# Will this change to a Trainium2 kernel pass its check?

The kernel runs 3 model parts in a row (swinl, vae, smol135) on the 8 cores of one Trainium2 chip. It is written with Tile and Bass and kept as a source tree under src/, which a build step joins into one file. The check builds it, runs it in the instruction-level simulator with the race detector on, and compares the outputs with a reference. The source before the change passes.

## The change

~~~diff
--- a/src/common/consts.py
+++ b/src/common/consts.py
@@ -60,10 +60,7 @@
     V.memset(m.c.rows1[:], 0.0)
     V.memset(m.s.v[64:128, 2, :], 0.0).then_inc(l.dve, 1)
 def late(m):
-    loads = [x for name, n in LATE for x in row(m, name, n)]
-    for _, out, src in loads:
-        m.nc.sync.dma_start(out=out, in_=src).then_inc(m.latesem, 16)
-    return 16 * len(loads)
+    return [x for name, n in LATE for x in row(m, name, n)]
 def columns(m, l, k, bank):
     n = (N_EARLY, N_LATE)[k]
     m.nc.tensor.transpose(out=m.bank[bank][:, 0:64].bitcast(BF16)[:, 0:n], in_=m.c.rows[k][:n, :], identity=m.c.eye[:n, :n]).then_inc(l.pe, 1)
--- a/src/common/stream.py
+++ b/src/common/stream.py
@@ -1,12 +1,15 @@
 RING = 10
 def rings(m):
     return [[m.tc.alloc_semaphore(f"stream{r}{k}") for k in range(RING)] for r in "ab"]
-def send(m, ring, loads, first=0):
-    q = m.nc.sync
-    for i, (_, out, src) in enumerate(loads, first):
+def send(m, ring, loads, first=0, small=(), sem=None):
+    q, each = m.nc.sync, -(-len(small) // max(len(loads), 1))
+    for n, (_, out, src) in enumerate(loads):
+        i = first + n
         if i >= RING:
             q.wait_ge(ring[i % RING], 16 * (i // RING))
         q.dma_start(out=out, in_=src).then_inc(ring[i % RING], 16)
+        for _, out, src in small[each * n : each * n + each]:
+            q.dma_start(out=out, in_=src).then_inc(sem, 16)
 def landed(engine, ring, i):
     engine.wait_ge(ring[i % RING], 16 * (i // RING + 1))
 def finished(ring, loads):
--- a/src/schedule.py
+++ b/src/schedule.py
@@ -28,20 +28,20 @@
         swinl_back.run(m)
         exchange.scatter(m, v.xs, s.xl, swinl_plan.pieces(), lambda: swinl_back.stats(m), v.st1, s.st1[:].rearrange("p k c s -> p (k c s)"))
         swinl_back.rows(m)
+        decode_prep.run(m)
         vae_blocks.first(m)
-        decode_prep.run(m)
         exchange.gather(m, v.st2, v.st2l[:], "R p f -> S p R f")
         vae_blocks.second(m)
         exchange.gather(m, v.st3, v.st3l[:], "R p f -> S p R f")
         vae_attn.normed(m)
         exchange.gather(m, v.ht[:].rearrange("p k (r t) -> p k r t", r=8), v.h[:], "R p k t -> S p k R t")
         vae_attn.queries(m)
-        exchange.collect(m, m.y0, lambda r: m.y0[160 * r : 160 * r + 160, :].rearrange("(s p) d -> p s d", p=80), s.yo[:80])
-        store(m, 0, m.y0, s.yo[:80], lambda t: t[0:160, :].rearrange("(s p) d -> p s d", p=80), 160)
         vae_attn.attend(m)
         exchange.gather(m, m.d.every, v.tail[:], "R p f -> S p R f")
         vae_attn.rows(m)
+        exchange.collect(m, m.y0, lambda r: m.y0[160 * r : 160 * r + 160, :].rearrange("(s p) d -> p s d", p=80), s.yo[:80])
         exchange.collect(m, m.y1, lambda r: m.y1[96 * r : 96 * r + 96, :], v.yo[:96, :])
+        store(m, 0, m.y0, s.yo[:80], lambda t: t[0:160, :].rearrange("(s p) d -> p s d", p=80), 160)
         store(m, 1, m.y1, v.yo[:96, :], lambda t: t[0:96, :], 96)
         decode_attn.run(m)
         exchange.gather(m, m.d.x1all, m.d.x1[:].rearrange("p f b -> p (f b)"), "R p f -> S p R f")
--- a/src/smol135/plan.py
+++ b/src/smol135/plan.py
@@ -1,13 +1,14 @@
 def cache(m, n):
     t, src = (m.d.kn if n == "k" else m.d.vn), m.ins[f"smol135_{n}_past"]
     return [(t, t[:, 3 * b : 3 * b + 3].rearrange("p h t d -> p h (t d)"), src[b, :, :, :].rearrange("h (p t) d -> p h (t d)", p=128)) for b in range(2)]
-def weights(m):
-    d, i = m.d, m.ins
-    out = []
-    for t, view, n in ((d.w3, d.w3[:, :, 0:576], "w_q"), (d.w3, d.w3[:, :, 576:768], "w_k"), (d.w3, d.w3[:, :, 768:960], "w_v"), (d.wg, d.wg[:], "w_gate"), (d.wu, d.wu[:], "w_up")):
+def weights(m, part):
+    d, i, out = m.d, m.ins, []
+    first = ((d.w3, d.w3[:, :, 0:576], "w_q"), (d.w3, d.w3[:, :, 576:768], "w_k"), (d.w3, d.w3[:, :, 768:960], "w_v"))
+    for t, view, n in (first, ((d.wg, d.wg[:], "w_gate"), (d.wu, d.wu[:], "w_up")))[part]:
         src = i["smol135_" + n]
         out += [(t, view[:, 0:4, :], src[0:512, :].rearrange("(k p) o -> p k o", p=128)), (t, view[0:64, 4, :], src[512:576, :])]
-    for c in range(2):
-        out += [(d.wo, d.wo[64 * c : 64 * c + 64, :, :], i["smol135_w_o"][:, :].rearrange("(h d) o -> d h o", d=64))]
-    return out + [(d.wd, d.wd[:96, :, :], i["smol135_w_down"][:, :].rearrange("(j p) o -> p j o", p=96))]
+    if part:
+        out += [(d.wo, d.wo[0:64, :, :], i["smol135_w_o"][:, :].rearrange("(h d) o -> d h o", d=64))]
+        out += [(d.wd, d.wd[:96, :, :], i["smol135_w_down"][:, :].rearrange("(j p) o -> p j o", p=96))]
+    return out
 
--- a/src/swinl/back.py
+++ b/src/swinl/back.py
@@ -13,7 +13,7 @@
         oproj.own_half(m, l)
         oproj.run(m, l, pe=1, dve=2)
         m.nc.sync.wait_ge(l.pe, 5)
-        loads = plan.rest(m) + vae_plan.weights(m) + decode_plan.cache(m, "k")
+        loads = plan.rest(m) + vae_plan.weights(m) + decode_plan.cache(m, "k") + decode_plan.cache(m, "v")
         stream.send(m, m.rings[1], loads)
         ln2.run(m, l, pe=1, act=0, dve=2)
         mlp.run(m, l, pe=7, act=7, dve=15)
--- a/src/swinl/front.py
+++ b/src/swinl/front.py
@@ -21,13 +21,13 @@
     with m.tc.tile_critical(name="swinl_front", done=done):
         first = plan.front(m)
         stream.send(m, m.rings[0], first)
-        nc.sync.wait_ge(l.dve, 3)
-        late = consts.late(m)
         m.pid_dve = nc.vector.snap(nc.vector.partition_id())
         m.half_dve = nc.vector.snap(m.pid_dve % 2)
         pid = nc.sync.snap(nc.sync.partition_id())
         second = plan.back(m, pid)
-        stream.send(m, m.rings[0], second, len(first))
+        late = consts.late(m)
+        nc.sync.wait_ge(l.dve, 3)
+        stream.send(m, m.rings[0], second, len(first), late, m.latesem)
         consts.load(m, l)
         ln1.run(m, l, pe=0, act=0, dve=3)
         nc.scalar.preload_act_table_set("natural_log_exp_and_others")
@@ -42,7 +42,7 @@
         for g in range(3):
             done[l.dve, at.dve + DVE[f"N{g}"]] = [s.mix[g][:]]
         done[m.vecsem, 16 * len(consts.EARLY)] = [c.rows[0][:]]
-        done[m.latesem, late] = [c.rows[1][:]]
+        done[m.latesem, 16 * len(late)] = [c.rows[1][:]]
         done[l.pool, pool] = whole([s.qz, s.qt, s.p])
         done[l.act, act] = whole([c.vec[0], c.eps, s.mv, s.rs, s.ht, s.kt, s.p, s.mx, s.pt, s.ln, s.rec, *m.bank])
         done[l.pe, pe] = whole([c.tab16, c.ones, s.h, s.ht, s.wq, s.wk, s.wv, *s.bias, s.qz, s.kt, s.v, s.p, s.pt, c.rows[0], *m.bank])
--- a/src/swinl/plan.py
+++ b/src/swinl/plan.py
@@ -13,7 +13,7 @@
     out = [(s.xo, s.xo[:80, :, :], i["swinl_x"][ds(half * OWN, OWN), :].rearrange("(s p) d -> p s d", p=80))]
     out += [(s.bo, s.bo[0:1, :], i["swinl_b_o"][:].rearrange("(o f) -> o f", o=1))]
     out += [(m.c.edge, m.c.edge[:], m.edges[ds(pid * 128, 128), :]), (m.c.sel, m.c.sel[:], m.halves[:, :]), (m.c.newmask, m.c.newmask[:2, :], m.newmask[:, :])]
-    out += [(s.wo, s.wo[:, 3 * k : 3 * k + 3, :], rows(i["swinl_w_o"][ds(at * 384, 384), :])) for k, at in enumerate((half, 1 - half))]
+    out = [(s.wo, s.wo[:, 3 * k : 3 * k + 3, :], rows(i["swinl_w_o"][ds(at * 384, 384), :])) for k, at in enumerate((half, 1 - half))] + out
     return out + [up(m, 0), down(m, 0), up(m, 1), down(m, 1), up(m, 2)]
 DOWN2, UP3, DOWN3 = 0, 1, 2
 def rest(m):
--- a/src/vae/attn.py
+++ b/src/vae/attn.py
@@ -1,9 +1,8 @@
-from src.common import norms, pipes, stream
+from src.common import norms, pipes
 from src.common.api import ALU, BF16, COPY, EXP, IDENT, X
 from src.common.consts import column
 from src.common.order import whole
 from src.smol135 import keys
-from src.smol135 import plan as decode_plan
 from src.vae.blocks import aggregate
 from src.vae.config import N, SCALE, TILES
 def normed(m):
@@ -59,8 +58,9 @@
         P.wait_ge(l.act, 3)
         for j, banks in ((0, (2, 3)), (1, (4, 5))):
             keys.flip(m, l, 4 + j, banks, pe=9 + 2 * j, act=4 + j, dve=6 + j)
+        V.tensor_copy(m.d.wo[64:128, :, :], m.d.wo[0:64, :, :]).then_inc(l.dve, 1)
         done[l.act, 6] = whole([v.qt, v.q2, m.d.kt, m.c.vec[1], *m.bank])
-        done[l.dve, 8] = whole([v.row, v.one, v.bk, v.qt, v.q2, m.d.kt, m.c.vec[1], *m.bank])
+        done[l.dve, 9] = whole([m.d.wo, v.row, v.one, v.bk, v.qt, v.q2, m.d.kt, m.c.vec[1], *m.bank])
         done[l.pe, 13] = whole([v.wq, v.wkt, v.h, v.qt, v.bk, m.d.kn, m.c.tab16, *m.bank])
 def scores(m, l):
     v, V, S, P = m.v, m.nc.vector, m.nc.scalar, m.nc.tensor
@@ -93,9 +93,6 @@
     v, l, V, S, P = m.v, m.lanes[0], m.nc.vector, m.nc.scalar, m.nc.tensor
     done = {}
     with m.tc.tile_critical(name="vae_attend", done=done):
-        loads = decode_plan.weights(m)
-        m.nc.sync.wait_ge(l.pe, 2)
-        stream.send(m, m.rings[1], loads)
         scores(m, l)
         rows_of_h(m, l, pe=2, act=2, dve=2)
         V.wait_ge(l.act, 2)
@@ -140,7 +137,6 @@
         V.wait_ge(l.dve, 16)
         V.tensor_copy(v.tail[:].rearrange("p (k t) -> p k t", k=4), v.yt[:, :, 80:96]).then_inc(l.dve, 1)
         S.preload_act_table_set("sqrt_and_others")
-        done |= stream.finished(m.rings[1], loads)
         done[l.act, 7] = whole([v.p, v.sm, v.mx, v.hn, v.ph, v.mix, m.c.vec[1], *m.bank])
         done[l.dve, 17] = whole([v.p, v.sm, v.mx, v.hn, v.pt, v.ph, v.mix, v.yt, v.tail, v.xin, m.c.vec[1], *m.bank])
         done[l.pe, 18] = whole([v.row, v.one, v.q2, v.ht, v.p, v.hn, v.pt, v.ph, v.wv, v.mix, v.wo, m.c.tab16, *m.bank])
--- a/src/vae/blocks.py
+++ b/src/vae/blocks.py
@@ -30,7 +30,7 @@
     v, l, V, S, P = m.v, m.lanes[1], m.nc.vector, m.nc.scalar, m.nc.tensor
     done = {}
     with m.tc.tile_critical(name="vae_first", done=done):
-        loads = decode_plan.cache(m, "v")
+        loads = decode_plan.weights(m, 0)
         m.nc.sync.wait_ge(l.dve, 13)
         stream.send(m, m.rings[0], loads)
         fold_keys(m, l)
@@ -66,6 +66,9 @@
     v, l, V, S, P = m.v, m.lanes[0], m.nc.vector, m.nc.scalar, m.nc.tensor
     done = {}
     with m.tc.tile_critical(name="vae_second", done=done):
+        loads = decode_plan.weights(m, 1)
+        m.nc.sync.wait_ge(l.dve, 11)
+        stream.send(m, m.rings[1], loads)
         aggregate(m, l, v.st2)
         norms.group_scale(m, l, 4, v.mv, "vae_g_r2", "vae_b_r2", v.ct[:], pe=0, act=0, dve=1)
         S.preload_act_table_set("silu_and_others")
@@ -90,6 +93,7 @@
         S.preload_act_table_set("sqrt_and_others")
         for j, banks in ((0, (0, 1)), (1, (2, 3))):
             keys.flip(m, l, 2 + j, banks, pe=6 + 2 * j, act=2 + j, dve=16 + j)
+        done |= stream.finished(m.rings[1], loads)
         done[l.act, 4] = whole([v.s2, v.sd, v.sc, v.sh, m.c.eps, m.d.kt, *m.bank])
         done[l.dve, 16] = whole([v.st3l])
         done[l.dve, 18] = whole([v.ct, v.st2, v.mv, v.d, v.sd, v.sc, v.sh, v.s2, v.xin, v.xs, m.d.kt, m.c.vec[1], m.c.edge, *m.bank])
~~~

## Review

The first question is in which order src/schedule.py runs its stages, since the change moves decode_prep, a collect and a store.

~~~text
$ cat -n src/schedule.py | sed -n '1,70p'
1	from contextlib import ExitStack
2	from concourse import mybir
3	from src.common import arena, consts, exchange, order, stream
4	from src.common.api import BF16, ds
5	from src.smol135 import attn as decode_attn
6	from src.smol135 import mlp as decode_mlp
7	from src.smol135 import prep as decode_prep
8	from src.swinl import back as swinl_back
9	from src.swinl import front as swinl_front
10	from src.swinl import plan as swinl_plan
11	from src.vae import attn as vae_attn
12	from src.vae import blocks as vae_blocks
13	class Machine:
14	    pass
15	def run(tc, ins, outs):
16	    with ExitStack() as stack:
17	        m = Machine()
18	        m.tc, m.nc, m.ins, m.outs = tc, tc.nc, ins, outs
19	        arena.draw(m, stack)
20	        m.lanes = [order.lanes(m, n) for n in "abc"]
21	        m.rings = stream.rings(m)
22	        consts.place(m)
23	        nc, s, v = m.nc, m.s, m.v
24	        m.y0, m.y1 = nc.dram_tensor("y0_all", [1280, 768], BF16), nc.dram_tensor("y1_all", [768, 512], BF16)
25	        nc.gpsimd.memset(v.xs[:], 0.0)
26	        swinl_front.run(m)
27	        exchange.swap(m, s.mixr, s.mix)
28	        swinl_back.run(m)
29	        exchange.scatter(m, v.xs, s.xl, swinl_plan.pieces(), lambda: swinl_back.stats(m), v.st1, s.st1[:].rearrange("p k c s -> p (k c s)"))
30	        swinl_back.rows(m)
31	        vae_blocks.first(m)
32	        decode_prep.run(m)
33	        exchange.gather(m, v.st2, v.st2l[:], "R p f -> S p R f")
34	        vae_blocks.second(m)
35	        exchange.gather(m, v.st3, v.st3l[:], "R p f -> S p R f")
36	        vae_attn.normed(m)
37	        exchange.gather(m, v.ht[:].rearrange("p k (r t) -> p k r t", r=8), v.h[:], "R p k t -> S p k R t")
38	        vae_attn.queries(m)
39	        exchange.collect(m, m.y0, lambda r: m.y0[160 * r : 160 * r + 160, :].rearrange("(s p) d -> p s d", p=80), s.yo[:80])
40	        store(m, 0, m.y0, s.yo[:80], lambda t: t[0:160, :].rearrange("(s p) d -> p s d", p=80), 160)
41	        vae_attn.attend(m)
42	        exchange.gather(m, m.d.every, v.tail[:], "R p f -> S p R f")
43	        vae_attn.rows(m)
44	        exchange.collect(m, m.y1, lambda r: m.y1[96 * r : 96 * r + 96, :], v.yo[:96, :])
45	        store(m, 1, m.y1, v.yo[:96, :], lambda t: t[0:96, :], 96)
46	        decode_attn.run(m)
47	        exchange.gather(m, m.d.x1all, m.d.x1[:].rearrange("p f b -> p (f b)"), "R p f -> S p R f")
48	        decode_mlp.share(m)
49	        exchange.gather(m, m.d.parts, m.d.part[:], "R p f -> S p R f")
50	        decode_mlp.total(m)
51	        nc.sync.dma_start(out=outs[2][:, :], in_=m.d.yo[:16, 0:576])
52	def store(m, n, there, mine, own, first):
53	    for arm in m.tc.SwitchCoreId([mybir.EngineType.SP], n=exchange.ARMS):
54	        if arm.logical % 8 == 0:
55	            m.nc.sync.dma_start(out=own(m.outs[n]), in_=mine)
56	            m.nc.sync.dma_start(out=m.outs[n][first:, :], in_=there[first:, :])
~~~

The schedule shows stages, with swinl output s.yo collected after vae_attn.queries before the change and after vae_attn.rows in the changed version. In which list is each tile placed?

~~~text
$ grep -rnE . src/common/arena.py
1:from types import SimpleNamespace
2:from src.common.api import BF16, F32, U8
3:SBUF_BYTES = 207 * 1024
4:B, F = BF16, F32
5:CONST = [
6:    ("c_tab32", F, 384), ("c_tab16", B, 256), ("c_ones", B, 128), ("c_ones32", F, 128), ("c_eps", F, 2),
7:    ("c_rows0", B, 128), ("c_vec0", F, 18), ("c_rows1", B, 128), ("c_vec1", F, 106), ("c_edge", F, 2), ("c_sel", F, 8), ("c_newmask", F, 36),
8:    ("v_xs", B, 100, 4), ("v_st1", F, 8, 48),
9:]
10:ATT = [
11:    ("s_x", B, 3, 768), ("s_h", B, 3, 768), ("s_ht", B, 6, 320), ("s_wq", B, 6, 384), ("s_wk", B, 6, 384), ("s_wv", B, 6, 384),
12:    ("s_bias0", B, 4, 576), ("s_bias1", B, 4, 576), ("s_bias2", B, 4, 576), ("s_bv", B, 384),
13:    ("s_qt", B, 3, 320), ("s_qz", B, 3, 4, 320), ("s_kt", B, 3, 320), ("s_v", B, 3, 384), ("s_p", B, 15, 384), ("s_mx", F, 32),
14:    ("s_pt", B, 4, 2, 1024), ("s_ln", F, 320), ("s_rec", F, 2, 320), ("s_st", F, 3, 2, 6), ("s_mv", F, 3, 2), ("s_rs", F, 6),
15:]
16:ATT_NEXT = [
17:    ("v_wc1", B, 3, 4, 512), ("v_wk", B, 4, 512), ("v_wkt", B, 4, 512), ("v_wc2", B, 3, 4, 512), ("v_wq", B, 4, 512), ("v_wv", B, 4, 512), ("v_wo", B, 4, 512),
18:    ("d_kn", B, 6, 11, 128), ("d_vn", B, 6, 11, 128),
19:]
20:BACK = [
21:    ("s_mix0", B, 2, 160), ("s_mix1", B, 2, 160), ("s_mix2", B, 2, 160), ("s_mixr0", B, 160), ("s_mixr1", B, 160), ("s_mixr2", B, 160),
22:    ("s_xl", B, 160, 4), ("s_xr", B, 160, 2), ("s_st1", F, 4, 2, 6), ("s_yo", B, 2, 768),
23:    ("s_st2", F, 2, 2, 6), ("s_mv2", F, 2, 2), ("s_rs2", F, 4), ("s_nb2", F, 2),
24:]
25:BACK_LOW = [
26:    ("s_mixo", B, 3, 160), ("s_wo", B, 6, 768), ("s_xo", B, 2, 768), ("s_bo", B, 768), ("s_h2", B, 2, 768), ("s_h2t", B, 6, 160), ("s_x1", B, 2, 2, 768), ("s_hid", B, 24, 160),
27:]
28:BACK_NEXT = [
29:    ("d_raw", B, 896), ("d_swap", B, 896), ("d_vnew", B, 3, 2, 64), ("d_sc", F, 12, 36), ("d_e", B, 12, 36), ("d_qa", F, 3, 18), ("d_qr", B, 2, 9, 2), ("d_kr", B, 3, 2),
30:    ("d_nx", F, 18), ("d_mx", F, 18), ("d_m18", F, 1), ("d_dg", F, 18), ("d_mb", F, 18), ("d_es", F, 18), ("d_rec", F, 18), ("d_rs2", F, 18, 2), ("d_un", F, 18, 2), ("d_mix", B, 2, 9),
31:    ("d_x", F, 5, 2), ("d_sq", B, 80), ("d_r", F, 32), ("d_t", F, 80), ("d_h", B, 80), ("d_every", B, 8, 64), ("d_x1", F, 5, 2), ("d_x1all", F, 8, 10),
32:    ("d_hid", B, 32), ("d_gs", F, 32), ("d_part", F, 80), ("d_parts", F, 8, 80), ("d_tot", F, 80), ("d_y2", B, 80), ("d_yo", B, 640), ("d_rt", F, 2, 2, 2),
33:]
34:MLPW = [(f"s_w{n}{c}", B, 6, 768) for c in range(4) for n in ("up", "dn")]
35:MLPW_NEXT = [
36:    ("d_kt", B, 6, 11, 128), ("d_wo", B, 9, 576), ("d_w3", B, 5, 960), ("d_wg", B, 5, 192), ("d_wu", B, 5, 192), ("d_wd", B, 2, 576),
37:    ("v_tmp", F, 4, 54), ("v_mv", F, 4, 2), ("v_d", F, 4), ("v_sd", F, 4), ("v_sc", F, 4), ("v_sh", F, 4), ("v_ct", F, 4), ("v_xin", F, 4, 96), ("v_s1", B, 4, 100), ("v_s2", B, 4, 98),
38:    ("v_st2l", F, 24), ("v_st2", F, 8, 24), ("v_st3l", F, 24), ("v_st3", F, 8, 24), ("v_h", B, 4, 96), ("v_ht", B, 4, 768), ("v_qt", B, 4, 96), ("v_q2", B, 4, 96),
39:    ("v_row", B, 96), ("v_bk", B, 4), ("v_hn", B, 6, 512), ("v_p", B, 768), ("v_mx", F, 4), ("v_sm", F, 4), ("v_one", B, 384), ("v_pt", B, 6, 96), ("v_ph", B, 4, 96),
40:    ("v_mix", B, 4, 96), ("v_yt", B, 4, 96), ("v_tail", B, 64), ("v_yo", B, 512),
(68 lines in all)
~~~

The lists put d_kn and d_vn in ATT_NEXT, d_kt, d_wo, d_w3, d_wg, d_wu and d_wd in MLPW_NEXT. How are the lists laid over one another, and do they carry byte offsets?

~~~text
$ cat -n src/common/arena.py | sed -n '34,68p'
34	MLPW = [(f"s_w{n}{c}", B, 6, 768) for c in range(4) for n in ("up", "dn")]
35	MLPW_NEXT = [
36	    ("d_kt", B, 6, 11, 128), ("d_wo", B, 9, 576), ("d_w3", B, 5, 960), ("d_wg", B, 5, 192), ("d_wu", B, 5, 192), ("d_wd", B, 2, 576),
37	    ("v_tmp", F, 4, 54), ("v_mv", F, 4, 2), ("v_d", F, 4), ("v_sd", F, 4), ("v_sc", F, 4), ("v_sh", F, 4), ("v_ct", F, 4), ("v_xin", F, 4, 96), ("v_s1", B, 4, 100), ("v_s2", B, 4, 98),
38	    ("v_st2l", F, 24), ("v_st2", F, 8, 24), ("v_st3l", F, 24), ("v_st3", F, 8, 24), ("v_h", B, 4, 96), ("v_ht", B, 4, 768), ("v_qt", B, 4, 96), ("v_q2", B, 4, 96),
39	    ("v_row", B, 96), ("v_bk", B, 4), ("v_hn", B, 6, 512), ("v_p", B, 768), ("v_mx", F, 4), ("v_sm", F, 4), ("v_one", B, 384), ("v_pt", B, 6, 96), ("v_ph", B, 4, 96),
40	    ("v_mix", B, 4, 96), ("v_yt", B, 4, 96), ("v_tail", B, 64), ("v_yo", B, 512),
41	]
42	STRETCHES = ((CONST,), (ATT, ATT_NEXT), (BACK + BACK_LOW,), (MLPW, MLPW_NEXT))
43	def size(entry):
44	    n = 4 if entry[1] == F32 else 2
45	    for d in entry[2:]:
46	        n *= d
47	    return -(-n // 32) * 32
48	def draw(m, stack):
49	    nc = m.nc
50	    stack.enter_context(nc.sbuf_tensor("arena", [128, SBUF_BYTES], U8))
51	    base = nc.sbuf_base - SBUF_BYTES
52	    for owner in "csvd":
53	        setattr(m, owner, SimpleNamespace())
54	    def lay(entries, at):
55	        for e in entries:
56	            t = nc.alloc_sbuf_tensor_at(e[0], [128, *e[2:]], e[1], offset=base + at)
57	            setattr(getattr(m, e[0][0]), e[0][2:], t)
58	            at += size(e)
59	        return at
60	    top = 0
61	    for uses in STRETCHES:
62	        low = top + sum(map(size, BACK)) if uses[0][0] is BACK[0] else None
63	        top = max([lay(u, top) for u in uses] + ([lay(BACK_NEXT, low)] if low else []))
64	        assert top <= SBUF_BYTES, (uses[0][0][0], top)
65	    m.bank = [nc.alloc_psum_tensor(f"bank{b}", [128, 512], F32) for b in range(8)]
66	    s = m.s
67	    s.bias, s.mix, s.mixr = ([getattr(s, f"{n}{g}") for g in range(3)] for n in ("bias", "mix", "mixr"))
68	    s.wup, s.wdn = ([getattr(s, f"w{n}{c}") for c in range(4)] for n in ("up", "dn"))
~~~

What does the swinl back stage hold on the sync queue, which waits stand ahead of its ring 1 loads, and what does its done table release?

~~~text
$ cat -n src/swinl/back.py | sed -n '1,34p'
1	from src.common import consts, stream
2	from src.common.order import whole
3	from src.smol135 import plan as decode_plan
4	from src.swinl import ln2, mlp, oproj, out, plan
5	from src.vae import plan as vae_plan
6	def run(m):
7	    s, l = m.s, m.lanes[1]
8	    done = {}
9	    with m.tc.tile_critical(name="swinl_back", done=done):
10	        consts.columns(m, l, 1, 7)
11	        m.nc.vector.wait_ge(l.pe, 1)
12	        consts.evacuate(m, l, 1, 7)
13	        oproj.own_half(m, l)
14	        oproj.run(m, l, pe=1, dve=2)
15	        m.nc.sync.wait_ge(l.pe, 5)
16	        loads = plan.rest(m) + vae_plan.weights(m) + decode_plan.cache(m, "k")
17	        stream.send(m, m.rings[1], loads)
18	        ln2.run(m, l, pe=1, act=0, dve=2)
19	        mlp.run(m, l, pe=7, act=7, dve=15)
20	        m.nc.scalar.preload_act_table_set("sqrt_and_others")
21	        out.residual_out(m, l, pe=31, act=31, dve=23)
22	        done |= stream.finished(m.rings[1], loads)
23	        done[l.act, 32] = whole([s.xl])
24	        done[l.act, 34] = whole([m.c.vec[1], m.c.eps, s.mv2, s.h2, s.rs2, s.nb2, s.h2t, s.hid, s.xr, *m.bank])
25	        done[l.dve, 26] = whole([m.c.vec[1], *s.mix, s.mixo, s.st2, s.mv2, s.rs2, s.nb2, s.h2, s.h2t, s.x1, s.xl, *m.bank])
26	        done[l.pe, 33] = whole([m.c.rows[1], m.c.tab16, m.c.ones, s.xo, s.bo, s.mixo, *s.mixr, s.wo, s.h2, s.h2t, *s.wup, *s.wdn, s.hid, s.x1, *m.bank])
27	def stats(m):
28	    s, l = m.s, m.lanes[2]
29	    with m.tc.tile_critical(name="swinl_stats", done={(l.dve, 1): whole([s.xl, s.st1])}):
30	        out.stats(m, l)
31	def rows(m):
32	    s, l = m.s, m.lanes[0]
33	    with m.tc.tile_critical(name="swinl_rows", done={(l.pe, 2): whole([s.xl, s.xr, m.c.tab16, *m.bank[:2]]), (l.dve, 1): whole([s.yo, m.bank[0]]), (l.act, 1): whole([s.yo, m.bank[1]])}):
34	        out.rows(m, l)
~~~

What does src/vae/blocks.py wait for before its loads on ring 0, and which counts on lane b and lane a guard the ones moved there?

~~~text
$ cat -n src/vae/blocks.py | sed -n '1,80p'
1	from src.common import norms, pipes, stream
2	from src.common.api import ALU, COPY, SILU
3	from src.common.consts import column
4	from src.common.order import whole
5	from src.smol135 import keys
6	from src.smol135 import plan as decode_plan
7	from src.vae.config import HALO, N, TILES, WIDE
8	FIRST, SECOND = (0, 1, 2, 3), (5, 6, 7, 4)
9	def aggregate(m, l, every):
10	    for k in range(TILES):
11	        i = m.nc.vector.bn_aggr(out=m.v.mv[:, k, :], in_=every[:, :, 6 * k : 6 * k + 6])
12	    i.then_inc(l.dve, 1)
13	def edges(m, l, t, n, act):
14	    V, w = m.nc.vector, t.shape[2]
15	    V.wait_ge(l.act, act)
16	    for a, side in ((0, 0), (w - n, 1)):
17	        i = V.tensor_scalar(out=t[:, :, a : a + n], in0=t[:, :, a : a + n], scalar1=m.c.edge[:, side : side + 1], scalar2=None, op0=ALU.mult)
18	    i.then_inc(l.dve, 1)
19	def fold_keys(m, l):
20	    v, V, S = m.v, m.nc.vector, m.nc.scalar
21	    for e in range(4):
22	        ps = pipes.flips(m, l, e, [v.wk[:, c, 128 * e : 128 * e + 128] for c in range(4)])
23	        if e % 2 == 0:
24	            V.wait_ge(l.pe, e + 1)
25	            V.tensor_copy(v.wkt[:, e, :], ps).then_inc(l.dve, 1)
26	        else:
27	            S.wait_ge(l.pe, e + 1)
28	            S.activation(out=v.wkt[:, e, :], in_=ps, func=COPY).then_inc(l.act, 1)
29	def first(m):
30	    v, l, V, S, P = m.v, m.lanes[1], m.nc.vector, m.nc.scalar, m.nc.tensor
31	    done = {}
32	    with m.tc.tile_critical(name="vae_first", done=done):
33	        loads = decode_plan.cache(m, "v")
34	        m.nc.sync.wait_ge(l.dve, 13)
35	        stream.send(m, m.rings[0], loads)
36	        fold_keys(m, l)
37	        V.tensor_tensor(out=v.ct[:], in0=column(m, "vae_b_c1c", n=4), in1=column(m, "vae_time", n=4), op=ALU.add)
38	        V.tensor_copy(v.tmp[:, :, 0:48].rearrange("p k (r s) -> p k r s", r=4), v.st1[:, 0:4, :].rearrange("p r (k s) -> p k r s", k=4))
39	        V.tensor_copy(v.tmp[:, :, 48:54], v.st1[:, 4, :].rearrange("p (k s) -> p k s", k=4)[:, :, 0:6]).then_inc(l.dve, 1)
40	        V.wait_ge(l.dve, 3)
41	        for k in range(TILES):
42	            i = V.bn_aggr(out=v.mv[:, k, :], in_=v.tmp[:, k, :])
43	        i.then_inc(l.dve, 1)
44	        norms.group_scale(m, l, 4, v.mv, "vae_g_r1", "vae_b_r1", None, pe=4, act=2, dve=4)
45	        S.preload_act_table_set("silu_and_others")
46	        S.wait_ge(l.dve, 12)
47	        for k in range(TILES):
48	            i = S.activation(out=v.s1[:, k, :], in_=v.xs[:, :, k], func=SILU, scale=v.sc[:, k : k + 1], bias=v.sh[:, k : k + 1])
49	        i.then_inc(l.act, 1)
50	        edges(m, l, v.s1, 2, act=4)
51	        P.wait_ge(l.dve, 13)
52	        pipes.conv(m, l, FIRST, v.wc1, v.s1, WIDE - 2)
53	        for k in range(TILES):
54	            V.wait_ge(l.pe, 7 + k)
55	            i = V.bn_stats(out=v.st2l[:, 6 * k : 6 * k + 6], in_=m.bank[FIRST[k]][:, 1 : 1 + N])
56	        i.then_inc(l.dve, 1)
57	        S.preload_act_table_set("sqrt_and_others")
58	        for j, banks in ((0, (5, 6)), (1, (7, 4))):
59	            keys.flip(m, l, j, banks, pe=10 + 2 * j, act=4 + j, dve=14 + j)
60	        done |= stream.finished(m.rings[0], loads)
61	        done[l.act, 6] = whole([v.wkt, v.s1, v.sd, v.sc, v.sh, v.xs, m.c.eps, m.d.kt, *m.bank])
62	        done[l.dve, 14] = whole([v.st2l])
63	        done[l.dve, 16] = whole([v.wkt, v.ct, v.tmp, v.st1, v.mv, v.d, v.sd, v.sc, v.sh, v.s1, m.d.kt, m.c.vec[1], m.c.edge, *m.bank])
64	        done[l.pe, 14] = whole([v.wk, v.wc1, v.mv, v.d, v.s1, m.d.kn, m.c.tab16, m.c.tab32, *m.bank])
65	def second(m):
66	    v, l, V, S, P = m.v, m.lanes[0], m.nc.vector, m.nc.scalar, m.nc.tensor
67	    done = {}
68	    with m.tc.tile_critical(name="vae_second", done=done):
69	        aggregate(m, l, v.st2)
70	        norms.group_scale(m, l, 4, v.mv, "vae_g_r2", "vae_b_r2", v.ct[:], pe=0, act=0, dve=1)
71	        S.preload_act_table_set("silu_and_others")
72	        S.wait_ge(l.dve, 10)
73	        for k in range(TILES):
74	            i = S.activation(out=v.s2[:, k, :], in_=m.bank[FIRST[k]][:, 0 : WIDE - 2], func=SILU, scale=v.sc[:, k : k + 1], bias=v.sh[:, k : k + 1])
75	        i.then_inc(l.act, 1)
76	        edges(m, l, v.s2, 1, act=2)
77	        P.wait_ge(l.dve, 11)
78	        pipes.conv(m, l, SECOND, v.wc2, v.s2, N)
79	        def residual(k):
80	            V.wait_ge(l.pe, 3 + k)
~~~

What does the swinl front stage order ahead of the late constants?

~~~text
$ cat -n src/swinl/front.py | sed -n '1,49p'
1	from src.common import consts, stream
2	from src.common.order import Lanes, whole
3	from src.swinl import attn, ln1, plan, qkv
4	from src.swinl.config import ACT, ACT_ORDER, DVE, DVE_ORDER, PAIRS, PE, PE_ORDER
5	def steps(m, l, at):
6	    one = {"S": attn.scores, "M": attn.maximum, "X": attn.exp, "O": attn.mix, "L": attn.log, "R": attn.reciprocal, "N": attn.divide}
7	    two = {"T": (attn.flip, 0), "U": (attn.flip, 1), "E": (attn.evacuate, 0), "F": (attn.evacuate, 1)}
8	    for name in (*PE_ORDER, *DVE_ORDER, *ACT_ORDER):
9	        kind, n = name[0], int(name[1:])
10	        if kind in one:
11	            one[kind](m, l, n, at)
12	        elif kind in two:
13	            two[kind][0](m, l, n, at, two[kind][1])
14	        else:
15	            (qkv.project if kind in "KQV" else qkv.evacuate)(m, l, name, at)
16	    for p in range(PAIRS):
17	        qkv.spread(m, l, p, at)
18	def run(m):
19	    nc, c, s, l = m.nc, m.c, m.s, m.lanes[0]
20	    done = {}
21	    with m.tc.tile_critical(name="swinl_front", done=done):
22	        first = plan.front(m)
23	        stream.send(m, m.rings[0], first)
24	        nc.sync.wait_ge(l.dve, 3)
25	        late = consts.late(m)
26	        m.pid_dve = nc.vector.snap(nc.vector.partition_id())
27	        m.half_dve = nc.vector.snap(m.pid_dve % 2)
28	        pid = nc.sync.snap(nc.sync.partition_id())
29	        second = plan.back(m, pid)
30	        stream.send(m, m.rings[0], second, len(first))
31	        consts.load(m, l)
32	        ln1.run(m, l, pe=0, act=0, dve=3)
33	        nc.scalar.preload_act_table_set("natural_log_exp_and_others")
34	        at = Lanes(pe=7, act=6, dve=20, pool=2)
35	        nc.vector.wait_ge(m.rings[0][plan.TABLES], 16)
36	        nc.vector.tensor_copy(c.tab16[:, 128:256], c.tab32[:, 128:256]).then_inc(l.dve, 1)
37	        at = at._replace(dve=at.dve + 1)
38	        steps(m, l, at)
39	        nc.scalar.preload_act_table_set("sqrt_and_others")
40	        pe, act, dve, pool = at.pe + len(PE), at.act + len(ACT), at.dve + len(DVE), at.pool + PAIRS
41	        done |= stream.finished(m.rings[0], first + second)
42	        for g in range(3):
43	            done[l.dve, at.dve + DVE[f"N{g}"]] = [s.mix[g][:]]
44	        done[m.vecsem, 16 * len(consts.EARLY)] = [c.rows[0][:]]
45	        done[m.latesem, late] = [c.rows[1][:]]
46	        done[l.pool, pool] = whole([s.qz, s.qt, s.p])
47	        done[l.act, act] = whole([c.vec[0], c.eps, s.mv, s.rs, s.ht, s.kt, s.p, s.mx, s.pt, s.ln, s.rec, *m.bank])
48	        done[l.pe, pe] = whole([c.tab16, c.ones, s.h, s.ht, s.wq, s.wk, s.wv, *s.bias, s.qz, s.kt, s.v, s.p, s.pt, c.rows[0], *m.bank])
49	        done[l.dve, dve] = done.get((l.dve, dve), []) + whole([c.tab16, c.tab32, c.ones, c.ones32, c.eps, c.vec[0], s.bo, c.rows1, s.x, s.h, s.st, s.mv, s.rs, s.ht, s.qt, s.v, s.bv, s.mx, s.pt, s.rec, *m.bank])
~~~

Which loads do the plans of src/swinl/plan.py return, in which order, and into which tiles, so that ring indices can be counted?

~~~text
$ cat -n src/swinl/plan.py | sed -n '1,34p'
1	from src.common.api import dram, ds
2	from src.swinl.config import OWN, TILES
3	X0, EYE, WQ, WK, TABLES, BIAS0, WV, BV = 0, 3, 4, 5, 6, 7, 8, 9
4	def front(m):
5	    s, c, i = m.s, m.c, m.ins
6	    bias = lambda g: (s.bias[g], s.bias[g][:], dram(i["swinl_pos_bias"], 896 + 4 * g * 2559, [[1, 128], [2559, 4], [1, 576]]))
7	    out = [(s.x, s.x[:p, t, :], i["swinl_x"][128 * t : 128 * t + p, :]) for t, p in TILES]
8	    out += [(c.tab32, c.tab32[:, 0:128], m.tables[:, 0:128]), (s.wq, s.wq[:], rows(i["swinl_w_q"])), (s.wk, s.wk[:], rows(i["swinl_w_k"]))]
9	    out += [(c.tab32, c.tab32[:, 128:384], m.tables[:, 128:384]), bias(0), (s.wv, s.wv[:], rows(i["swinl_w_v"]))]
10	    return out + [(s.bv, s.bv[:], dram(i["swinl_b_v"], 0, [[0, 128], [1, 384]])), bias(1), bias(2)]
11	def back(m, pid):
12	    s, i, half = m.s, m.ins, pid % 2
13	    out = [(s.xo, s.xo[:80, :, :], i["swinl_x"][ds(half * OWN, OWN), :].rearrange("(s p) d -> p s d", p=80))]
14	    out += [(s.bo, s.bo[0:1, :], i["swinl_b_o"][:].rearrange("(o f) -> o f", o=1))]
15	    out += [(m.c.edge, m.c.edge[:], m.edges[ds(pid * 128, 128), :]), (m.c.sel, m.c.sel[:], m.halves[:, :]), (m.c.newmask, m.c.newmask[:2, :], m.newmask[:, :])]
16	    out += [(s.wo, s.wo[:, 3 * k : 3 * k + 3, :], rows(i["swinl_w_o"][ds(at * 384, 384), :])) for k, at in enumerate((half, 1 - half))]
17	    return out + [up(m, 0), down(m, 0), up(m, 1), down(m, 1), up(m, 2)]
18	DOWN2, UP3, DOWN3 = 0, 1, 2
19	def rest(m):
20	    return [down(m, 2), up(m, 3), down(m, 3)]
21	def up(m, c):
22	    return m.s.wup[c], m.s.wup[c][:], rows(m.ins["swinl_w_up"][:, 768 * c : 768 * c + 768])
23	def down(m, c):
24	    return m.s.wdn[c], m.s.wdn[c][:], rows(m.ins["swinl_w_down"][768 * c : 768 * c + 768, :])
25	def rows(view):
26	    return view.rearrange("(f p) c -> p f c", p=128)
27	def pieces():
28	    spans = [[(c, max(160 * c, 96 * r - 2), min(160 * c + 160, 96 * r + 98, 768)) for c in range(8)] for r in range(8)]
29	    spans = [[x for x in row if x[1] < x[2]] for row in spans]
30	    out = [[] for _ in range(8)]
31	    for r, row in enumerate(spans):
32	        for c, a, b in row:
33	            out[c].append((r, a - 160 * c, a - 96 * r + 2, b - a, 16 // len(row)))
34	    return out
~~~

What do the constants do in src/common/consts.py with rows1, and how many early and late rows are there?

~~~text
$ cat -n src/common/consts.py | sed -n '1,75p'
1	import numpy as np
2	from src.common.api import BF16, dram
3	EARLY = [("swinl_g_a", 6), ("swinl_b_a", 6), ("swinl_b_q", 3), ("swinl_b_k", 3)]
4	LATE = [
5	    ("swinl_g_m", 6), ("swinl_b_m", 6), ("swinl_b_up", 24), ("swinl_b_down", 6),
6	    ("vae_g_r1", 4), ("vae_b_r1", 4), ("vae_b_c1c", 4), ("vae_time", 4), ("vae_g_r2", 4), ("vae_b_r2", 4), ("vae_b_c2c", 4),
7	    ("vae_g_at", 4), ("vae_b_at", 4), ("vae_b_q", 4), ("vae_b_k", 4), ("vae_b_v", 4), ("vae_b_o", 4),
8	    ("smol135_g_a", 5), ("smol135_g_m", 5), ("smol135_cos", 1), ("smol135_sin", 1),
9	]
10	N_EARLY, N_LATE = sum(n for _, n in EARLY), sum(n for _, n in LATE)
11	DVE, POOL = 3, 2
12	def place(m):
13	    nc = m.nc
14	    eye = np.eye(128, dtype=np.float32)
15	    group = np.kron(np.eye(8, dtype=np.float32), np.full((16, 16), 1.0 / 16, np.float32))
16	    m.tables = nc.inline_tensor(np.concatenate([eye, eye[::-1], group], axis=1), name="tables")
17	    edge = np.ones((8, 128, 2), np.float32)
18	    edge[0, :, 0] = edge[7, :, 1] = 0.0
19	    m.edges = nc.inline_tensor(edge.reshape(1024, 2), name="edges")
20	    half = np.repeat(np.eye(2, dtype=np.float32), 64, axis=0)
21	    sign = np.where(np.arange(128) % 64 < 32, -1.0, 1.0).astype(np.float32)[:, None]
22	    m.halves = nc.inline_tensor(np.concatenate([half, half / 8, half * sign, half * sign / 8], axis=1), name="halves")
23	    col = np.arange(36)
24	    mask = np.where((col[None, :] // 18 == np.arange(2)[:, None]) & (col[None, :] % 2 == 0), 0.0, -1e30).astype(np.float32)
25	    m.newmask = nc.inline_tensor(mask, name="newmask")
26	    c = m.c
27	    c.eye, c.flip, c.eye32, c.group = c.tab16[:, 0:128], c.tab16[:, 128:256], c.tab32[:, 0:128], c.tab32[:, 256:384]
28	    c.rows, c.vec = [c.rows0, c.rows1], [c.vec0, c.vec1]
29	    m.col = {}
30	    for k, names in enumerate((EARLY, LATE)):
31	        at = 0
32	        for name, n in names:
33	            m.col[name] = k, at
34	            at += n
35	    m.vecsem, m.latesem = m.tc.alloc_semaphore("vectors"), m.tc.alloc_semaphore("late_vectors")
36	def row(m, name, n):
37	    (k, at), src = m.col[name], m.ins[name]
38	    t = m.c.rows[k]
39	    if n == 1:
40	        return [(t, t[at : at + 1, :], dram(src, 0, [[0, 1], [0, 4], [1, 32]]))]
41	    flat = src[:] if len(src.shape) == 1 else src[0, :]
42	    whole = src.shape[-1] // 128
43	    out = [(t, t[at : at + whole, :], flat[0 : 128 * whole].rearrange("(r f) -> r f", f=128))]
44	    if whole < n:
45	        out += [(t, t[at + whole : at + n, 0:64], flat[128 * whole :].rearrange("(r f) -> r f", f=64))]
46	    return out
47	def load(m, l):
48	    nc, V, P = m.nc, m.nc.vector, m.nc.tensor
49	    for name, n in EARLY:
50	        ((_, out, src),) = row(m, name, n)
51	        nc.scalar.dma_start(out=out, in_=src).then_inc(m.vecsem, 16)
52	    nc.scalar.preload_act_table_set("sqrt_and_others")
53	    nc.gpsimd.memset(m.s.qz[:], 0.0).then_inc(l.pool, 1)
54	    nc.gpsimd.memset(m.s.p[:, :, 320:384], 0.0).then_inc(l.pool, 1)
55	    V.memset(m.c.ones[:], 1.0).then_inc(l.dve, 1)
56	    V.memset(m.c.ones32[:], 1.0).then_inc(l.dve, 1)
57	    V.memset(m.c.eps[:, 0:1], 1e-5)
58	    V.memset(m.c.eps[:, 1:2], 1e-6)
59	    V.memset(m.s.bo[:], 0.0)
60	    V.memset(m.c.rows1[:], 0.0)
61	    V.memset(m.s.v[64:128, 2, :], 0.0).then_inc(l.dve, 1)
62	def late(m):
63	    loads = [x for name, n in LATE for x in row(m, name, n)]
64	    for _, out, src in loads:
65	        m.nc.sync.dma_start(out=out, in_=src).then_inc(m.latesem, 16)
66	    return 16 * len(loads)
67	def columns(m, l, k, bank):
68	    n = (N_EARLY, N_LATE)[k]
69	    m.nc.tensor.transpose(out=m.bank[bank][:, 0:64].bitcast(BF16)[:, 0:n], in_=m.c.rows[k][:n, :], identity=m.c.eye[:n, :n]).then_inc(l.pe, 1)
70	def evacuate(m, l, k, bank):
71	    n = (N_EARLY, N_LATE)[k]
72	    m.nc.vector.tensor_copy(m.c.vec[k][:], m.bank[bank][:, 0:64].bitcast(BF16)[:, 0:n]).then_inc(l.dve, 1)
73	def column(m, name, f=0, n=1):
74	    k, at = m.col[name]
75	    return m.c.vec[k][:, at + f : at + f + n]
~~~

The front stage sends 12 first loads and 12 second loads on a ring of 10 semaphores, by the plan lines if TILES holds three entries. What does finished record per semaphore when loads exceed the ring?

~~~text
$ cat -n src/common/stream.py | sed -n '1,16p'
1	RING = 10
2	def rings(m):
3	    return [[m.tc.alloc_semaphore(f"stream{r}{k}") for k in range(RING)] for r in "ab"]
4	def send(m, ring, loads, first=0):
5	    q = m.nc.sync
6	    for i, (_, out, src) in enumerate(loads, first):
7	        if i >= RING:
8	            q.wait_ge(ring[i % RING], 16 * (i // RING))
9	        q.dma_start(out=out, in_=src).then_inc(ring[i % RING], 16)
10	def landed(engine, ring, i):
11	    engine.wait_ge(ring[i % RING], 16 * (i // RING + 1))
12	def finished(ring, loads):
13	    done = {}
14	    for i, (t, _, _) in enumerate(loads):
15	        done.setdefault((ring[i % RING], 16 * (i // RING + 1)), []).append(t[:])
16	    return done
~~~

What does queries of src/vae/attn.py do on lanes and banks, where the new copy on the vector engine is placed?

~~~text
$ cat -n src/vae/attn.py | sed -n '8,66p'
8	from src.vae.config import N, SCALE, TILES
9	def normed(m):
10	    v, l, V, S = m.v, m.lanes[1], m.nc.vector, m.nc.scalar
11	    done = {}
12	    with m.tc.tile_critical(name="vae_normed", done=done):
13	        aggregate(m, l, v.st3)
14	        norms.group_scale(m, l, 0, v.mv, "vae_g_at", "vae_b_at", None, pe=0, act=0, dve=1)
15	        S.preload_act_table_set("exp_and_others")
16	        V.wait_ge(l.dve, 9)
17	        S.wait_ge(l.dve, 9)
18	        for k in range(TILES):
19	            sc, sh = v.sc[:, k : k + 1], v.sh[:, k : k + 1]
20	            if k < 2:
21	                V.tensor_scalar(out=v.h[:, k, :], in0=v.xin[:, k, :], scalar1=sc, scalar2=sh, op0=ALU.mult, op1=ALU.add).then_inc(l.dve, 1)
22	            else:
23	                S.activation(out=v.h[:, k, :], in_=v.xin[:, k, :], func=IDENT, scale=sc, bias=sh).then_inc(l.act, 1)
24	        done[l.act, 3] = whole([v.h, v.xin, v.sd, v.sc, v.sh, m.c.eps])
25	        done[l.dve, 11] = whole([v.h, v.xin, v.st3, v.mv, v.d, v.sd, v.sc, v.sh, m.c.vec[1], m.bank[0]])
26	        done[l.pe, 2] = whole([v.mv, v.d, m.c.tab32, m.bank[0]])
27	def queries(m):
28	    v, l, V, S, P = m.v, m.lanes[2], m.nc.vector, m.nc.scalar, m.nc.tensor
29	    done = {}
30	    with m.tc.tile_critical(name="vae_queries", done=done):
31	        V.memset(v.row[:], 0.0)
32	        V.memset(v.one[:], 1.0)
33	        V.tensor_copy(v.bk[:], column(m, "vae_b_k", n=4)).then_inc(l.dve, 1)
34	        pipes.dense(m, l, (1, 2, 3, 4), v.wq, v.h, N)
35	        for o in range(TILES):
36	            ps, b = m.bank[1 + o][:, 0:N], column(m, "vae_b_q", o)
37	            if o % 2 == 0:
38	                S.wait_ge(l.pe, o + 1)
39	                S.activation(out=v.qt[:, o, :], in_=ps, func=IDENT, bias=b).then_inc(l.act, 1)
40	            else:
41	                V.wait_ge(l.pe, o + 1)
42	                V.tensor_scalar(out=v.qt[:, o, :], in0=ps, scalar1=b, scalar2=None, op0=ALU.add).then_inc(l.dve, 1)
43	        P.wait_ge(l.act, 2)
44	        P.wait_ge(l.dve, 3)
45	        pipes.dense(m, l, (5, 6, 7, 0), v.wkt, v.qt, N)
46	        for e in range(TILES):
47	            i = P.matmul(m.bank[1][0:1, 0:N], lhsT=v.bk[:, e : e + 1], rhs=v.qt[:, e, :], start=e == 0, stop=e == TILES - 1)
48	        i.then_inc(l.pe, 1)
49	        for o in range(TILES):
50	            ps = m.bank[(5, 6, 7, 0)[o]][:, 0:N]
51	            if o % 2 == 0:
52	                S.wait_ge(l.pe, 5 + o)
53	                S.activation(out=v.q2[:, o, :], in_=ps, func=COPY, scale=SCALE).then_inc(l.act, 1)
54	            else:
55	                V.wait_ge(l.pe, 5 + o)
56	                V.tensor_scalar(out=v.q2[:, o, :], in0=ps, scalar1=SCALE, scalar2=None, op0=ALU.mult).then_inc(l.dve, 1)
57	        V.wait_ge(l.pe, 9)
58	        V.tensor_scalar(out=v.row[0:1, :], in0=m.bank[1][0:1, 0:N], scalar1=SCALE, scalar2=None, op0=ALU.mult).then_inc(l.dve, 1)
59	        P.wait_ge(l.act, 3)
60	        for j, banks in ((0, (2, 3)), (1, (4, 5))):
61	            keys.flip(m, l, 4 + j, banks, pe=9 + 2 * j, act=4 + j, dve=6 + j)
62	        done[l.act, 6] = whole([v.qt, v.q2, m.d.kt, m.c.vec[1], *m.bank])
63	        done[l.dve, 8] = whole([v.row, v.one, v.bk, v.qt, v.q2, m.d.kt, m.c.vec[1], *m.bank])
64	        done[l.pe, 13] = whole([v.wq, v.wkt, v.h, v.qt, v.bk, m.d.kn, m.c.tab16, *m.bank])
65	def scores(m, l):
66	    v, V, S, P = m.v, m.nc.vector, m.nc.scalar, m.nc.tensor
~~~

How many loads does src/vae/plan.py return, which decides whether ring 1 wraps past ten semaphores?

~~~text
$ grep -rnE . src/vae/plan.py
1:def weights(m):
2:    v, i = m.v, m.ins
3:    rows = lambda n: i["vae_w_" + n][:, :].rearrange("(k p) o -> p k o", p=128)
4:    conv = lambda t, n: (t, t[:].rearrange("p j k o -> p (j k) o"), i["vae_w_" + n][:, :, :].rearrange("j (k p) o -> p (j k) o", p=128))
5:    out = [conv(v.wc1, "c1"), (v.wk, v.wk[:], rows("k")), conv(v.wc2, "c2")]
6:    return out + [(t, t[:], rows(n)) for t, n in ((v.wq, "q"), (v.wv, "v"), (v.wo, "o"))]
~~~

In src/smol135/attn.py, how does the output product read both halves of d.wo?

~~~text
$ cat -n src/smol135/attn.py | sed -n '98,147p'
98	    d, V, P = m.d, m.nc.vector, m.nc.tensor
99	    for t in range(BLOCKS + 1):
100	        if t % 6 == 0:
101	            P.wait_ge(l.act, act + 1 + t // 6)
102	        if t == BLOCKS:
103	            P.wait_ge(l.dve, dve + 1)
104	            P.matmul(m.bank[4][:, 32:50], lhsT=m.c.ones32[:], rhs=d.es[:], start=True, stop=True).then_inc(l.pe, 1)
105	        for j in range(PAIRS):
106	            lhs = d.vn[:, j, t, :] if t < BLOCKS else d.vnew[:, j % 3, :, :].rearrange("p c i -> p (c i)")
107	            i = P.matmul(m.bank[3][:, COLS * j : COLS * j + COLS], lhsT=lhs, rhs=d.e[:, t, COLS * j : COLS * j + COLS], start=t + j == 0, stop=t == BLOCKS, skip_group_check=True)
108	    i.then_inc(l.pe, 1)
109	    V.wait_ge(l.act, act + 2)
110	    V.tensor_reduce(out=d.es[:], in_=d.e[:].rearrange("p t (j c) -> p j t c", c=2), axis=XY, op=ALU.add).then_inc(l.dve, 1)
111	    V.wait_ge(l.pe, pe + 1)
112	    V.reciprocal(d.rec[:], m.bank[4][:, 32:50]).then_inc(l.dve, 1)
113	    V.wait_ge(l.dve, dve + 2)
114	    V.tensor_tensor(out=d.rs2[:], in0=d.rec[:].unsqueeze(2).broadcast_to([128, 18, 2]), in1=m.c.sel[:, 0:2].unsqueeze(1).broadcast_to([128, 18, 2]), op=ALU.mult).then_inc(l.dve, 1)
115	    V.wait_ge(l.pe, pe + 2)
116	    V.wait_ge(l.dve, dve + 3)
117	    V.tensor_tensor(out=d.un[:], in0=m.bank[3][:, 0:36].rearrange("p (j c) -> p j c", c=2), in1=d.rs2[:], op=ALU.mult).then_inc(l.dve, 1)
118	    V.wait_ge(l.dve, dve + 4)
119	    V.tensor_tensor(out=d.mix[:].rearrange("p b h -> p (b h)"), in0=d.un[:, :, 0], in1=d.un[:, :, 1], op=ALU.add).then_inc(l.dve, 1)
120	def out(m, l, pe, dve):
121	    d, V, P = m.d, m.nc.vector, m.nc.tensor
122	    P.wait_ge(l.dve, dve)
123	    for f in range(FEATS):
124	        n = 128 if f < 4 else 64
125	        for h in range(HEADS):
126	            i = P.matmul(m.bank[5][:n, 2 * f : 2 * f + 2], lhsT=d.wo[:, h, 128 * f : 128 * f + n], rhs=d.mix[:, :, h], start=h == 0, stop=h == HEADS - 1)
127	    i.then_inc(l.pe, 1)
128	    V.wait_ge(l.pe, pe + 1)
129	    V.tensor_tensor(out=d.x1[:, 0:4, :].rearrange("p f b -> p (f b)"), in0=m.bank[5][:, 0:8], in1=d.x[:, 0:4, :].rearrange("p f b -> p (f b)"), op=ALU.add)
130	    V.tensor_tensor(out=d.x1[:64, 4, :], in0=m.bank[5][:64, 8:10], in1=d.x[:64, 4, :], op=ALU.add).then_inc(l.dve, 1)
131	def run(m):
132	    d, l = m.d, m.lanes[2]
133	    done = {}
134	    with m.tc.tile_critical(name="decode_attn", done=done):
135	        tokens(m, l)
136	        as4 = lambda t: t.rearrange("p (r f b) -> p r f b", r=1, b=2)
137	        rms.run(m, l, 0, d.x[:].unsqueeze(1), "smol135_g_a", as4(d.h[:, 0:10]), pe=0, act=0, dve=2)
138	        m.nc.scalar.preload_act_table_set("exp_and_others")
139	        project(m, l, pe=1, act=1, dve=6)
140	        rope(m, l, pe=4, act=3, dve=11)
141	        scores(m, l, pe=6, dve=17)
142	        softmax(m, l, pe=8, act=3, dve=21)
143	        mix(m, l, pe=10, act=3, dve=26)
144	        out(m, l, pe=12, dve=31)
145	        done[l.act, 5] = whole([d.r, m.c.eps, m.bank[0], d.raw, d.sc, d.e, m.bank[1], m.bank[2]])
146	        done[l.dve, 32] = whole([d.every, d.x, d.sq, d.t, d.r, d.h, m.c.vec[1], d.raw, d.swap, d.vnew, d.qa, d.rt, d.qr, d.kr, d.sc, m.c.newmask, d.nx, d.mx, d.m18, d.dg, d.mb, m.c.tab32, d.e, d.es, d.rec, d.rs2, m.c.sel, d.un, d.mix, d.x1, *m.bank])
147	        done[l.pe, 13] = whole([m.c.ones, m.c.ones32, d.sq, d.h, d.w3, d.raw, d.swap, m.c.tab16, d.kr, d.qr, d.kt, d.mx, m.c.tab32, d.dg, d.es, d.vn, d.vnew, d.e, d.wo, d.mix, *m.bank])
~~~

The last lines show that the output product reads both halves of d.wo. What does the check of the changed kernel return?

## Verdict

1. The change sends d.vn in swinl_back, d.w3 in vae_first, d.wg, d.wu, d.wo and d.wd in vae_second, interleaves late vectors, and moves decode_prep and the y0 collect.
2. d.vn lies at 61952 to 78848 of the ATT stretch, over s_p, s_mx and s_pt. Front lists s.pt and s.mx at final counts (front.py 46 to 49); Tile orders aliases on those.
3. The decode weights lie over s_wup and s_wdn. back.py line 26 lists these at pe 33, so the earlier loads wait for the MLP.
4. Ring 1 in back carries 3 + 6 + 2 + 2 = 13 loads; loads 10 to 12 wait for 16 on semaphores 0 to 2, and finished lists 32. Ring 1 in second has 6 loads, ring 0 in first has 6.
5. The sync wait of 11 in second is met by edges; nothing on that path needs the later loads.
6. The late vectors make 23 loads, 2 per second load, 24 places. The wait of dve 3 still follows the rows1 memset.
7. d.wo[64:128] is now a vector copy in queries: count 8 + 1 = 9, listed; Tile adds the wait for the ring and releases decode_attn. Both halves were the same source before.
8. The heaviest risk is the partition-shifting copy; this is open but likely harmless. The kernel likely passes.

Forecast: passes.

## The check

~~~text
tile_stack_swinl_vae_smol135.py: 32 modules, 1390 lines
Relative error of output 0 in the simulator: 3.998e-03
Relative error of output 1 in the simulator: 4.599e-03
Relative error of output 2 in the simulator: 5.481e-03
1 passed
~~~

## What the pass rests on

The check passed with relative errors of 3.998e-03, 4.599e-03 and 5.481e-03, so the partition-shifting copy runs correctly. The wait of dve 3 in front, around which the change rearranges the sync queue, is taken away next. Does the race detector report the rows1 or s.bo writes?

The changed front stage sends s.wo, s.xo, s.bo and the late vectors on the sync queue in one interleaved stream. Its guard against the vector engine's memsets of s.bo and rows1 in consts.load is the sync wait for the third vector increment, which the change moved below the reading of the partition id. Tile adds no waits between the instructions of one section body, and the ring waits count DMAs. Without the wait, the DMA writes of s.bo and rows1 and the memsets of the same bytes are unordered, so the detector should report a data race.

~~~diff
--- a/src/swinl/front.py
+++ b/src/swinl/front.py
@@ -26,7 +26,6 @@
         pid = nc.sync.snap(nc.sync.partition_id())
         second = plan.back(m, pid)
         late = consts.late(m)
-        nc.sync.wait_ge(l.dve, 3)
         stream.send(m, m.rings[0], second, len(first), late, m.latesem)
         consts.load(m, l)
         ln1.run(m, l, pe=0, act=0, dve=3)
~~~

Data race: the race detector should stop the run with a RaceCondition between a sync DMA write of rows1 or s.bo and the vector engine's memset of the same tile in swinl_front.

~~~text
tile_stack_swinl_vae_smol135.py: 32 modules, 1389 lines
E   concourse.bass_interp.WorkerRaceCondition: Worker process crashed during simulation: 1 (exit code 1), 2 (exit code 1), 3 (exit code 1), 4 (exit code 1), 5 (exit code 1), 6 (exit code 1), 7 (exit code 1), 8 (exit code 1)
E   Worker 1 raised bass_rust.RaceCondition: Single-core race (core 0)
E   WRITE(timed_kernel/c_rows1_101) without proper synchronization with prior op WRITE(timed_kernel/c_rows1_101) which is DVE instruction #6, but this WRITE is only synchronized with DVE instructions through #0. The current op is SDMA packets on HWDGE queue of SP (qSPDynamicHW) engines 0,1,2,3,4,5 (#13 on engine 0).
E   Prior Instruction I-320 : DVE Memset out=[dt.uint32@timed_kernel/c_rows1_101_set:[[64, 128], [1, 64]]] mode=Const constant=0  layer=timed_kernel
E   Current Instruction I-263 :  SP DMACopy out=[dt.bfloat16@timed_kernel/c_rows1_101_set:[[128, 6], [1, 128]]] in=[dt.bfloat16@swinl_g_m_set:[[128, 6], [1, 128]]] queue=qSPDynamicHW mode=Copy oob_is_err=True cce_op=AluOpType.bypass single_packet=False ant_dge_precooked=True  update:S[late_vectors]+=16 layer=timed_kernel
E   Prior WRITE AP: PhysicalAccessPattern(ap=[[64, 128], [1, 64]], offset=0, dtype=dt.uint32, dynamic_ap_info=None, memref='timed_kernel/c_rows1_101', memsetref='timed_kernel/c_rows1_101_set', shape_register=None, bass_ap=None)
E   Current WRITE AP: PhysicalAccessPattern(ap=[[128, 6], [1, 128]], offset=0, dtype=dt.bfloat16, dynamic_ap_info=None, memref='timed_kernel/c_rows1_101', memsetref='timed_kernel/c_rows1_101_set', shape_register=None, bass_ap=None)
E   Shadow view of prior WRITE:17
E   Shadow view of current WRITE:252
E   Prior Instruction Traceback:
E     File "test_sim_stack_swinl_vae_smol135.py", line 1161, in test_tile_stack_swinl_vae_smol135
E       _rtest()
E     File "test_sim_stack_swinl_vae_smol135.py", line 867, in test_tile_stack_swinl_vae_smol135
E       _ret = tile_stack_swinl_vae_smol135_kernel(tc, ins, outs)
E     File "src/main.py:22, in tile_stack_swinl_vae_smol135_kernel
E       schedule__run(tc, ins, outs)
E     File "src/schedule.py:26, in schedule__run
E       swinl_front__run(m)
E     File "src/swinl/front.py:30, in swinl_front__run
E       common_consts__load(m, l)
E     File "src/common/consts.py:60, in common_consts__load
E       V.memset(m.c.rows1[:], 0.0)
E   Current Instruction Traceback:
E     File "test_sim_stack_swinl_vae_smol135.py", line 1161, in test_tile_stack_swinl_vae_smol135
E       _rtest()
E     File "test_sim_stack_swinl_vae_smol135.py", line 867, in test_tile_stack_swinl_vae_smol135
E       _ret = tile_stack_swinl_vae_smol135_kernel(tc, ins, outs)
E     File "src/main.py:22, in tile_stack_swinl_vae_smol135_kernel
E       schedule__run(tc, ins, outs)
E     File "src/schedule.py:26, in schedule__run
E       swinl_front__run(m)
E     File "src/swinl/front.py:29, in swinl_front__run
E       common_stream__send(m, m.rings[0], second, len(first), late, m.latesem)
E     File "src/common/stream.py:12, in common_stream__send
E       q.dma_start(out=out, in_=src).then_inc(sem, 16)
E   caused by RuntimeError: in instruction I-263: OpDebugInfo(OpDebugInfoData { op_name: None, tensorizer_id: None, filename: Some("tile_stack_swinl_vae_smol135.py"), lineno: Some(224), bass_funcname: Some("common_stream__send"), kernel_name: Some("test_tile_stack_swinl_vae_smol135:timed_kernel"), 
E   (The other workers' errors are in this exception's `raised`, and on stderr.)
1 failed
~~~

## Why

In the changed src/swinl/front.py the sync queue waits for count 3 on the vector lane before stream.send issues the late vectors into c.rows1. The third increment follows the rows1 memset in src/common/consts.py, so the memset comes first. The changed kernel passed with that wait. With only the wait removed, worker 1 raised RaceCondition: the DMA write from swinl_g_m, which increments late_vectors, against the vector memset of c_rows1. The printed report names no race on s.bo. The runs do not isolate the earlier decode weight and cache loads, the d.wo copy in src/vae/attn.py, or the moved decode_prep, y0 collect and store. Before the change and in the passing version, the late DMA writes to rows1 stood behind a sync wait on the memset's lane, and without that wait the changed kernel raced.

Read before the verdict: src/schedule.py:1-70, src/common/arena.py:34-68, src/swinl/back.py:1-34, src/vae/blocks.py:1-80, src/swinl/front.py:1-49, src/swinl/plan.py:1-34, src/common/consts.py:1-75, src/common/stream.py:1-16, src/vae/attn.py:8-66, src/smol135/attn.py:98-147.
